# Will this change to a Trainium2 kernel pass its check?

The kernel runs 3 model parts in a row (qformer, siglip, santa) on the 8 cores of one Trainium2 chip. It is written with Tile and Bass and kept as a source tree under src/, which a build step joins into one file. The check builds it, runs it in the instruction-level simulator with the race detector on, and compares the outputs with a reference. The source before the change passes.

## The change

~~~diff
--- a/src/santa/layer.py
+++ b/src/santa/layer.py
@@ -12,18 +12,18 @@
     return gate
 def columns(kit, plan, wires, pack, received):
     with section(kit, "santa_project") as s:
-        turned = attention.turn_keys(s, plan, (2, 3, 4, 5), (0, 1, 6, 7))
+        joined = project.join(s, plan, 6)
+        project.start(s, plan)
+        turned = attention.turn_keys(s, plan, (0, 1, 2), (0, 1, 7))
         keys = attention.keep_keys(s, plan, turned, "act")
-        joined = project.join(s, plan, 4)
-        pace(s, 6, 3)
-        project.start(s, plan)
+        pace(s, 5, 3)
         arrived = project.arrive(s, plan, pack, received)
         s.wait("pe", joined)
         sent = project.project(s, plan, arrived)
         s.keep([sent], plan.sent)
-        s.banks(keys, 0, 1, 6, 7)
+        s.banks(keys, 0, 1, 7)
         s.banks([sent], 2, 3)
-        s.banks([joined], 4)
+        s.banks([joined], 6)
         s.rest(received, plan.hT, plan.w, plan.b, plan.k, plan.kT, pack.cols)
         s.rest(kit.consts.eye, kit.consts.ones)
     wires.post("qkv", [scatter(plan.received[:, :, :], plan.sent[:, :], "R (S b) n -> S b R n")])
@@ -32,16 +32,18 @@
     with section(kit, "santa_attention") as s:
         s.gate(delay=LEAVE)
         attention.start_scores(s, plan)
-        pace(s, 5, 0)
+        turned = attention.turn_keys(s, plan, (3, 4, 5), (0, 1, 7))
+        keys = attention.keep_keys(s, plan, turned, "act")
+        pace(s, 3, 2)
         *ready, values = attention.spread(s, plan)
         warm(s, 2, 0)
-        scored = attention.scores(s, plan, ready)
+        scored = attention.scores(s, plan, [*ready, *keys])
         exps, last, mixed = attention.attend(s, plan, scored, values)
         s.keep([mixed], plan.mix)
-        s.banks([mixed], 0, 3, 4)
+        s.banks([mixed], 0, 1, 3, 4)
         s.banks([exps[1]], 5, 6)
         s.banks([last], 7)
-        s.rest(plan.received, plan.q, plan.k_row, plan.kT, plan.v, plan.p, plan.pT, plan.own, plan.far)
+        s.rest(plan.received, plan.q, plan.k, plan.k_row, plan.kT, plan.v, plan.p, plan.pT, plan.own, plan.far)
         s.rest(*plan.soft.tensors, kit.consts.eye)
     wires.post("mix", [gather(plan.all_mix[:, :, :], plan.mix[:, :], ROWS)])
 def finish(kit, plan, wires, x):
--- a/src/santa/loads.py
+++ b/src/santa/loads.py
@@ -2,13 +2,14 @@
 from src.santa import config as c
 def source(kit, plan):
     ins = kit.ins
+    tiles = [ins["santa_" + name].rearrange("(k p) n -> k (p n)", p=128) for name in ("w_k", "w_v")]
+    spots = [plan.w_kv[i * c.TILES : (i + 1) * c.TILES, :] for i in range(2)]
+    yield "w_kv of santa", plan.w_kv, [*zip(spots, tiles)]
+    yield "w_q of santa", plan.w, [(plan.w[:, :, 0 : c.COLS], ins["santa_w_q"].rearrange("(k p) n -> p k n", p=128))]
     k, v = (ins[f"santa_{name}_past"][:, 0, :, :] for name in "kv")
     yield "k of santa", plan.k, [(plan.k[:, :, :, :], k.rearrange("(m i) (p j) e -> (i p) m j e", i=2, j=5))]
     pairs, rest = v[:, 0:256, :].rearrange("b (p j) e -> p b j e", j=2), v[:, 256:320, :].rearrange("b s e -> s b e")
     yield "v of santa", plan.v, [(plan.v[:, :, 0:2, :], pairs), (plan.v[0:64, :, 2, :], rest)]
-    tiles = [ins["santa_" + name].rearrange("(k p) n -> k (p n)", p=128) for name in ("w_k", "w_v")]
-    yield "w_kv of santa", plan.w_kv, [(plan.w_kv[:, i, :], tile) for i, tile in enumerate(tiles)]
-    yield "w_q of santa", plan.w, [(plan.w[:, :, 0 : c.COLS], ins["santa_w_q"].rearrange("(k p) n -> p k n", p=128))]
     yield by_rows("w_o of santa", plan.w_o, ins["santa_w_o"])
 def late_vectors(kit, pack):
     for name in ("g_a", "b_a"):
--- a/src/santa/plan.py
+++ b/src/santa/plan.py
@@ -7,7 +7,6 @@
         lay = kit.line_up
         for name, tensor in {
             **lay("a4", {"t_w": bf(128, c.TILES, c.COLS + 2 * c.THIN)}),
-            **lay("a2", {"w_kv": bf(c.TILES, 2, 128 * c.THIN)}),
             **lay("a3", {"t_k": bf(128, 6, 5, 128), "t_v": bf(128, c.BLOCK, 3, 128)}),
             **lay("act", {"t_kT": bf(128, c.BLOCK, c.KEYS), "t_w_o": bf(128, c.TILES, c.COLS)}),
             **lay("kv", {"t_hT": bf(128, c.TILES, c.ROWS), "t_q": bf(128, c.BLOCK, 32), "k_row": bf(c.BLOCK, 128)}),
@@ -24,6 +23,7 @@
                 },
                 at=22080,
             ),
+            **lay("out", {"w_kv": bf(2 * c.TILES, 128 * c.THIN)}),
             **lay("out", {"t_all_y2": bf(c.ROWS, 8, c.COLS)}),
         }.items():
             setattr(self, name.removeprefix("t_"), tensor)
--- a/src/santa/project.py
+++ b/src/santa/project.py
@@ -4,11 +4,11 @@
     out, n = s.kit.f32(2)[: c.ROWS, : c.COLS + 2 * c.THIN], c.ROWS
     s.op("pe", (), s.kit.pe.matmul, out, s.kit.consts.ones[:, :n], plan.b[:, :], start=True, stop=False)
 def turn_kv(s, plan, bank):
-    spots = s.kit.bf16(bank)[:, : 2 * c.THIN * c.TILES].rearrange("p (i n k) -> p i n k", i=2, n=c.THIN)
-    return flips(s, [(spots[:, i, n, :], plan.w_kv[:, i, n :: c.THIN]) for i in range(2) for n in range(c.THIN)])
+    spots = s.kit.bf16(bank)[:, : 2 * c.THIN * c.TILES].rearrange("p (n i) -> p n i", n=c.THIN)
+    return flips(s, [(spots[:, n, :], plan.w_kv[:, n :: c.THIN]) for n in range(c.THIN)])
 def join(s, plan, bank):
-    turned = s.kit.bf16(bank)[:, : 2 * c.THIN * c.TILES].rearrange("p (n k) -> p k n", k=c.TILES)
-    return copy(s, "dve", plan.w[:, :, c.COLS :], turned)
+    turned = s.kit.bf16(bank)[:, : 2 * c.THIN * c.TILES].rearrange("p (n i k) -> p k i n", i=2, k=c.TILES)
+    return copy(s, "dve", plan.w[:, :, c.COLS :].rearrange("p k (i n) -> p k i n", i=2), turned)
 def arrive(s, plan, pack, received):
     grouped = received[:, 0:6, :].rearrange("p R (k r) -> p k R r", k=c.ONCE_TILES)
     marks = []
--- a/src/siglip/layer.py
+++ b/src/siglip/layer.py
@@ -1,7 +1,6 @@
 from src.common.exchange import gather, scatter
 from src.common.matmul import pace, preload, touch
 from src.common.order import LEAVE, section
-from src.santa import attention as keys_ahead
 from src.santa import config as after
 from src.santa import project
 from src.siglip import attention, close, fold, mlp
@@ -27,7 +26,7 @@
     wires.post("mix3", [scatter(plan.all_a[:, :, :], plan.mix_a[:, :, :], "R p S n -> S p R n"), thin])
 def feed_forward(kit, plan, wires, stream, all_y0):
     rows, sums, banks = (5, 6, 7), (3, 4, 2), (6, 7, 0, 1, 5)
-    stream.batch("v of santa", kit.lines.opened + 1)
+    stream.batch("w_q of santa", kit.lines.opened + 1)
     with section(kit, "siglip_feed_forward") as s:
         s.gate(delay=LEAVE)
         preload(s, kit.ACT.Gelu_apprx_tanh)
@@ -56,29 +55,26 @@
         s.rest(kit.consts.eye, kit.consts.power, kit.consts.eye4, kit.consts.ones, kit.consts.ones4, kit.consts.zeros)
     wires.post("parts3", [scatter(plan.parts[:, :], plan.part[:, :], "R (S r) n -> S (R r) n")])
 def hand_over(kit, plan, wires, stream, next_plan, gate):
-    stream.batch("w_q of santa", gate)
+    stream.batch("k of santa", gate)
     with section(kit, "siglip_fold") as s:
         preload(s, kit.ACT.Exp)
-        turned = keys_ahead.turn_keys(s, next_plan, (0, 1), (6, 7))
-        pace(s, 6, 0)
+        weights = project.turn_kv(s, next_plan, 6)
+        pace(s, 8, 0)
         summed, rows = fold.rows(s, plan, (3, 4, 2))
         s.keep(summed[2:], plan.parts)
-        pace(s, 2, 1)
-        s.wait("pe", *rows)
-        weights = project.turn_kv(s, next_plan, 4)
-        pace(s, 2, 1)
-        keys = keys_ahead.keep_keys(s, next_plan, turned, "act")
+        pace(s, 10, 1)
         done = fold.hand_over(s, plan, 5, after.EPS, rows)
         s.keep([done], plan.xn3T)
         s.keep(rows, plan.y1)
-        s.banks(rows, 3, 2)
-        s.banks([*rows, weights], 4)
+        s.banks(rows, 3, 2, 4)
+        s.banks([weights], 6)
         s.banks([done], 5)
-        s.banks(keys, 6, 7)
-        s.rest(plan.y1, plan.wide, next_plan.k, next_plan.kT, next_plan.w_kv, *plan.stats.tensors[:4])
+        s.rest(plan.y1, plan.wide, next_plan.w_kv, *plan.stats.tensors[:4])
         s.rest(kit.consts.fold, kit.consts.eye, kit.consts.power)
     wires.post("xn3", [gather(plan.all_xn3T[:, :, :], plan.xn3T[:, :], "R p n -> S p R n")])
+    stream.batch("v of santa", kit.lines.opened + 1)
     with section(kit, "siglip_widen") as s:
+        s.gate(delay=LEAVE)
         s.keep([fold.widen(s, plan)], plan.y1_wide, plan.y1)
     wires.post("cols3", [scatter(plan.x2_cols[:, :], plan.y1_wide[:, :], "R r (S n) -> S (R r) n")])
 def rows_out(kit, plan, wires):
~~~

## Review

The diff moves w_kv in src/santa/plan.py from the "a2" line to the "out" line, directly before all_y2, and gives it a new shape. Starting from that hunk: which tensors stand beside w_kv, and which offsets are given there?

~~~text
$ cat -n src/santa/plan.py | sed -n '1,60p'
1	from src.common.arena import BF16, F32
2	from src.common.softmax import Soft
3	from src.santa import config as c
4	class Plan:
5	    def __init__(self, kit, vec_at):
6	        bf = lambda *shape: (list(shape), BF16)
7	        lay = kit.line_up
8	        for name, tensor in {
9	            **lay("a4", {"t_w": bf(128, c.TILES, c.COLS + 2 * c.THIN)}),
10	            **lay("a2", {"w_kv": bf(c.TILES, 2, 128 * c.THIN)}),
11	            **lay("a3", {"t_k": bf(128, 6, 5, 128), "t_v": bf(128, c.BLOCK, 3, 128)}),
12	            **lay("act", {"t_kT": bf(128, c.BLOCK, c.KEYS), "t_w_o": bf(128, c.TILES, c.COLS)}),
13	            **lay("kv", {"t_hT": bf(128, c.TILES, c.ROWS), "t_q": bf(128, c.BLOCK, 32), "k_row": bf(c.BLOCK, 128)}),
14	            **lay("row", {"t_p": bf(128, 2, c.KEYS), "t_pT": bf(128, 3, c.BLOCK * c.HEADS)}),
15	            **lay("row", {"far": bf(2, 6, c.KEYS)}, at=7168),
16	            **lay(
17	                "wire",
18	                {
19	                    "t_sent": bf(c.ROWS, c.COLS + 2 * c.THIN),
20	                    "received": bf(c.BLOCK, 8, c.COLS + 2 * c.THIN),
21	                    "t_mix": bf(128, c.HEADS * c.BLOCK),
22	                    "t_all_mix": bf(128, 8, c.HEADS * c.BLOCK),
23	                    "t_y2": bf(c.ROWS, c.COLS),
24	                },
25	                at=22080,
26	            ),
27	            **lay("out", {"t_all_y2": bf(c.ROWS, 8, c.COLS)}),
28	        }.items():
29	            setattr(self, name.removeprefix("t_"), tensor)
30	        rows = {"t_b": bf(1, c.COLS + 2 * c.THIN), "t_b_o": bf(1, c.COLS)}
31	        rows |= {"own": bf(2, 32), "own32": ([2, 32], F32)}
32	        self.b, self.b_o, self.own, self.own32 = lay("vec", rows, vec_at).values()
33	        self.soft = Soft(kit, "sa", "vec", vec_at + 2048, 128, 2)
34	    def posts(self, before):
35	        return {
36	            "y1": [before.all_y1[:, :, :, :]],
37	            "qkv": [self.received[:, :, :]],
38	            "mix": [self.all_mix[:, :, :]],
39	            "y2": [self.all_y2[:, :, :]],
40	        }
41	def constants(s, plan):
42	    pool = s.kit.pool
43	    own = plan.own32[:, :].rearrange("p (j g) -> p j g", j=2)
44	    blank = s.op("pool", (), pool.memset, own, 0.0)
45	    select = {"out": own, "in_": own, "compare_op": s.kit.ALU.not_equal, "fill": 1.0, "base": 0}
46	    made = s.op("pool", [blank], pool.affine_select, **select, pattern=[[-1, 2], [0, 16]], channel_multiplier=1)
47	    done = s.op("pool", [made], pool.tensor_copy, plan.own[:, :], plan.own32[:, :])
48	    s.keep([done], plan.own, plan.own32)
49	def distances(s, plan):
50	    pool, new = s.kit.pool, plan.far[:, :, c.PAST :]
51	    s.op("pool", (), pool.memset, plan.far[:, :, : c.PAST], 0.0)
52	    blank = s.op("pool", (), pool.memset, new, c.FAR)
53	    select = {"out": new, "in_": new, "compare_op": s.kit.ALU.not_equal, "fill": 0.0, "base": 0}
54	    select |= {"pattern": [[2, 6], [-1, c.BLOCK]], "channel_multiplier": 1}
55	    s.keep([s.op("pool", [blank], pool.affine_select, **select)], plan.far)
~~~

The printed lines show line_up placing w_kv on "a2" before and "out" after, next to all_y2, with no offset given on those two lines. Following lay = kit.line_up at line 7: where is line_up defined, and which tensors share "out"?

~~~text
$ grep -rnE 'line_up|lay\(|"out"|ARENA|def place|"a4"|"wire"' src
src/common/norm.py:10:        self.tensors = list(kit.line_up(zone, {f"{name}_{k}": f32(n) for k, n in sizes}, at).values())
src/common/kit.py:15:        self.place, self.line_up = self.arena.place, self.arena.line_up
src/common/arena.py:11:    "a4": 9216,
src/common/arena.py:14:    "wire": 33792,
src/common/arena.py:15:    "out": 4096,
src/common/arena.py:33:    def place(self, name, zone, at, shape, dtype=BF16):
src/common/arena.py:40:    def line_up(self, zone, items, at=0):
src/common/consts.py:7:        at = kit.line_up(
src/common/softmax.py:8:        placed = kit.line_up(zone, {f"{name}_{k}": ([rows, n], F32) for k in ("nb", "sm", "rc")}, at)
src/qformer/plan.py:8:        lay = kit.line_up
src/qformer/plan.py:9:        for name, tensor in lay(
src/qformer/plan.py:30:        wide = list(lay("act", wide, at=3 * c.DIM * 2).values())
src/qformer/plan.py:34:        self.memT, self.w_2, self.v_2 = lay("a1", after).values()
src/qformer/plan.py:35:        self.w_ck, self.w_cv, self.w_o, self.w_co = lay(
src/qformer/plan.py:44:        self.w_up, self.w_down = lay("a3", {"w_up": bf(128, c.TILES, c.HIDDEN), "w_down": bf(128, c.TILES, c.DIM)}).values()
src/qformer/plan.py:45:        self.ck_a, self.ck_b, self.cv = lay(
src/qformer/plan.py:48:        self.w_cq, self.mixT, self.xn, self.x1T, self.x2T, self.hid, self.cq_a, self.cq_b = lay(
src/qformer/plan.py:61:        self.rows, self.wide = lay("act", {"rows0": ([32, c.DIM], F32), "wide0": bf(32, c.DIM)}, at=12288).values()
src/qformer/plan.py:66:        placed = kit.line_up(
src/qformer/plan.py:67:            "wire",
src/qformer/plan.py:100:        for name, tensor in kit.line_up("vec", items, at).items():
src/santa/plan.py:7:        lay = kit.line_up
src/santa/plan.py:9:            **lay("a4", {"t_w": bf(128, c.TILES, c.COLS + 2 * c.THIN)}),
src/santa/plan.py:10:            **lay("a2", {"w_kv": bf(c.TILES, 2, 128 * c.THIN)}),
src/santa/plan.py:11:            **lay("a3", {"t_k": bf(128, 6, 5, 128), "t_v": bf(128, c.BLOCK, 3, 128)}),
src/santa/plan.py:12:            **lay("act", {"t_kT": bf(128, c.BLOCK, c.KEYS), "t_w_o": bf(128, c.TILES, c.COLS)}),
src/santa/plan.py:13:            **lay("kv", {"t_hT": bf(128, c.TILES, c.ROWS), "t_q": bf(128, c.BLOCK, 32), "k_row": bf(c.BLOCK, 128)}),
src/santa/plan.py:14:            **lay("row", {"t_p": bf(128, 2, c.KEYS), "t_pT": bf(128, 3, c.BLOCK * c.HEADS)}),
src/santa/plan.py:15:            **lay("row", {"far": bf(2, 6, c.KEYS)}, at=7168),
src/santa/plan.py:16:            **lay(
src/santa/plan.py:17:                "wire",
src/santa/plan.py:27:            **lay("out", {"t_all_y2": bf(c.ROWS, 8, c.COLS)}),
src/santa/plan.py:32:        self.b, self.b_o, self.own, self.own32 = lay("vec", rows, vec_at).values()
src/santa/plan.py:45:    select = {"out": own, "in_": own, "compare_op": s.kit.ALU.not_equal, "fill": 1.0, "base": 0}
src/santa/plan.py:53:    select = {"out": new, "in_": new, "compare_op": s.kit.ALU.not_equal, "fill": 0.0, "base": 0}
src/build.py:181:    def place(name):
src/siglip/plan.py:9:        lay = kit.line_up
src/siglip/plan.py:11:            **lay("a4", {f"w_{n}": bf(128, c.TILES, c.COLS) for n in "qkv"}),
src/siglip/plan.py:12:            **lay("a2", {"s_w_o": bf(128, 8, c.DIM), "w_thin": bf(128, c.DIM)}),
src/siglip/plan.py:13:            **lay("a1", {"s_w_up": bf(128, c.TILES, c.HIDDEN)}),
(47 lines in all)
~~~

The grep shows zone "out" sized 4096 at src/common/arena.py line 15 and line_up at line 40; seven of 47 lines were cut, so whether siglip/plan.py uses "out" is not yet shown. How does line_up assign offsets, and does anything there record or check tensors sharing a zone?

~~~text
$ cat -n src/common/arena.py | sed -n '1,60p'
1	from concourse import mybir
2	BF16, F32 = mybir.dt.bfloat16, mybir.dt.float32
3	ZONES = {
4	    "const": 5120,
5	    "vec": 26624,
6	    "act": 21760,
7	    "a0": 22528,
8	    "a1": 22528,
9	    "a2": 26880,
10	    "a3": 18432,
11	    "a4": 9216,
12	    "kv": 7168,
13	    "row": 11264,
14	    "wire": 33792,
15	    "out": 4096,
16	}
17	BANKS = ((0, 1), (2,), (3,), (4, 5), (6, 7))
18	class Arena:
19	    def __init__(self, nc, slab):
20	        self.nc, self.base, self.at = nc, slab, {}
21	        offset = 0
22	        for name, size in ZONES.items():
23	            self.at[name] = (offset, size)
24	            offset += size
25	        self.size = offset
26	        self.banks = {}
27	        for group in BANKS:
28	            name = "bank" + "".join(map(str, group))
29	            self.banks |= dict.fromkeys(group, nc.alloc_psum_tensor(name, [128, 512 * len(group)], F32))
30	    @staticmethod
31	    def total():
32	        return sum(ZONES.values())
33	    def place(self, name, zone, at, shape, dtype=BF16):
34	        start, size = self.at[zone]
35	        need = mybir.dt.size(dtype)
36	        for n in shape[1:]:
37	            need *= n
38	        assert at % 32 == 0 and at + need <= size, (name, zone, at, need, size)
39	        return self.nc.alloc_sbuf_tensor_at(name, list(shape), dtype, offset=self.base + start + at)
40	    def line_up(self, zone, items, at=0):
41	        placed = {}
42	        for name, (shape, dtype) in items.items():
43	            placed[name] = self.place(name, zone, at, shape, dtype)
44	            need = mybir.dt.size(dtype)
45	            for n in shape[1:]:
46	                need *= n
47	            at += (need + 31) // 32 * 32
48	        return placed
49	    def f32(self, bank):
50	        first = next(group[0] for group in BANKS if bank in group)
51	        return self.banks[bank][:, (bank - first) * 512 : (bank - first + 1) * 512]
52	    def bf16(self, bank):
53	        return self.f32(bank).bitcast(BF16)
54	    def wide(self, bank):
55	        assert any(len(group) == 2 and group[0] == bank for group in BANKS)
56	        return self.banks[bank][:, :]
~~~

line_up starts each call at the offset given, 0 by default, and nothing compares calls, so w_kv and all_y2 both start at byte 0 of "out". Following the layer.py hunks: what order of sections, batches, banks, keeps and rests surrounds turn_keys and all_y2?

~~~text
$ cat -n src/santa/layer.py | sed -n '1,75p'
1	from src.common.exchange import gather, scatter
2	from src.common.matmul import pace, touch, warm
3	from src.common.order import LEAVE, section
4	from src.santa import attention, close, project
5	from src.santa.plan import distances
6	ROWS = "R p n -> S p R n"
7	def prepare(kit, plan):
8	    with section(kit, "santa_prepare") as s:
9	        gate = s.gate(delay=LEAVE)
10	        s.keep([s.op("pool", (), kit.pool.memset, plan.q[:, :, :], 0.0)], plan.q)
11	        distances(s, plan)
12	    return gate
13	def columns(kit, plan, wires, pack, received):
14	    with section(kit, "santa_project") as s:
15	        turned = attention.turn_keys(s, plan, (2, 3, 4, 5), (0, 1, 6, 7))
16	        keys = attention.keep_keys(s, plan, turned, "act")
17	        joined = project.join(s, plan, 4)
18	        pace(s, 6, 3)
19	        project.start(s, plan)
20	        arrived = project.arrive(s, plan, pack, received)
21	        s.wait("pe", joined)
22	        sent = project.project(s, plan, arrived)
23	        s.keep([sent], plan.sent)
24	        s.banks(keys, 0, 1, 6, 7)
25	        s.banks([sent], 2, 3)
26	        s.banks([joined], 4)
27	        s.rest(received, plan.hT, plan.w, plan.b, plan.k, plan.kT, pack.cols)
28	        s.rest(kit.consts.eye, kit.consts.ones)
29	    wires.post("qkv", [scatter(plan.received[:, :, :], plan.sent[:, :], "R (S b) n -> S b R n")])
30	def attend(kit, plan, wires, stream):
31	    stream.batch("w_o of santa", kit.lines.opened + 1)
32	    with section(kit, "santa_attention") as s:
33	        s.gate(delay=LEAVE)
34	        attention.start_scores(s, plan)
35	        pace(s, 5, 0)
36	        *ready, values = attention.spread(s, plan)
37	        warm(s, 2, 0)
38	        scored = attention.scores(s, plan, ready)
39	        exps, last, mixed = attention.attend(s, plan, scored, values)
40	        s.keep([mixed], plan.mix)
41	        s.banks([mixed], 0, 3, 4)
42	        s.banks([exps[1]], 5, 6)
43	        s.banks([last], 7)
44	        s.rest(plan.received, plan.q, plan.k_row, plan.kT, plan.v, plan.p, plan.pT, plan.own, plan.far)
45	        s.rest(*plan.soft.tensors, kit.consts.eye)
46	    wires.post("mix", [gather(plan.all_mix[:, :, :], plan.mix[:, :], ROWS)])
47	def finish(kit, plan, wires, x):
48	    with section(kit, "santa_close") as s:
49	        warm(s, 2, 2)
50	        close.residual(s, plan, x)
51	        touch(s, 2, plan.w_o[:, 15, :])
52	        pace(s, 8, 2)
53	        done = close.project(s, plan)
54	        s.keep([done], plan.y2)
55	        s.banks([done], 1, 2)
56	        s.rest(x, plan.all_mix, plan.w_o, plan.b_o, kit.consts.eye, kit.consts.ones)
57	    wires.to_first("y2", lambda rank: [(plan.all_y2[:, rank, :], plan.y2[:, :])])
58	def output(kit, plan):
59	    kit.sp.dma_start(kit.outs[2][:, :].rearrange("p (R n) -> p R n", R=8), plan.all_y2[:, :, :])
~~~

Line 57 fills all_y2 on the first core and line 59 reads it, so a w_kv in "out" would have to be dead by then; the santa sections hand banks on at lines 24-26, 41-43 and 55. Following turn_keys, keep_keys and scores in the diff: which banks, engines and waits do they use in src/santa/attention.py?

~~~text
$ cat -n src/santa/attention.py | sed -n '1,80p'
1	from src.common.matmul import chain, copy, flips, warm
2	from src.common.softmax import expo, inverse, peak, share
3	from src.santa import config as c
4	LAST = slice(0, c.KEYS - 256)
5	NEW = slice(64, 64 + c.BLOCK)
6	def turn_keys(s, plan, pairs, banks):
7	    turned = []
8	    for m, number in zip(pairs, banks):
9	        bank = s.kit.bf16(number)[:, : 5 * 128]
10	        done = flips(s, [(bank[:, j * 128 : (j + 1) * 128], plan.k[:, m, j, :]) for j in range(5)])
11	        turned.append((m, bank.rearrange("p (j i n) -> p i n j", j=5, i=2), done))
12	    return turned
13	def keep_keys(s, plan, turned, engine):
14	    marks = []
15	    for m, bank, done in turned:
16	        for i in range(2):
17	            out = plan.kT[:, 2 * m + i, : c.PAST].rearrange("p (n j) -> p n j", j=5)
18	            mark = copy(s, engine, out, bank[:, i, :, :], [done])
19	        marks.append(mark)
20	    return marks
21	def spread(s, plan):
22	    kit, thin = s.kit, c.THIN
23	    part = lambda at: plan.received[:, :, c.COLS + at : c.COLS + at + thin]
24	    row = copy(s, "act", plan.k_row[:, :].rearrange("p (R n) -> p R n", R=8), part(0))
25	    values = part(thin).unsqueeze(1).to_broadcast([c.BLOCK, c.BLOCK, 8, thin])
26	    v_out = copy(s, "act", plan.v[NEW, :, 2, :].rearrange("p b (R n) -> p b R n", R=8), values)
27	    heads = kit.bf16(3)[:, : c.HEADS * c.BLOCK]
28	    own = [plan.received[:, g // 2, g % 2 * 128 : g % 2 * 128 + 128] for g in range(c.HEADS)]
29	    flipped = flips(s, [(heads[:, g * c.BLOCK : (g + 1) * c.BLOCK], query) for g, query in enumerate(own)])
30	    turned = kit.bf16(4)[:, : c.BLOCK]
31	    key = flips(s, [(turned, plan.k_row[:, :])], [row])
32	    by_pair = heads.rearrange("p (g m i) -> p i m g", g=c.HEADS, i=2)
33	    for i in range(2):
34	        q_out = copy(s, "dve", plan.q[:, i::2, 16 * i : 16 * i + 16], by_pair[:, i, :, :], [flipped], scale=c.SCALE)
35	    k_out = copy(s, "dve", plan.kT[:, :, c.PAST :], turned.unsqueeze(1).to_broadcast([128, c.BLOCK, c.BLOCK]), [key])
36	    return q_out, k_out, v_out
37	def regions(kit):
38	    return [kit.f32((5, 6)[m // 4])[m % 4 * 32 : m % 4 * 32 + 32, : c.KEYS] for m in range(6)]
39	def start_scores(s, plan):
40	    for m, out in enumerate(regions(s.kit)):
41	        chain(s, out, [(plan.own[:, :], plan.far[:, m, :])], stop=False)
42	def scores(s, plan, spread_marks):
43	    kit, marks = s.kit, []
44	    s.wait("pe", *spread_marks)
45	    for m, out in enumerate(regions(kit)):
46	        marks.append(chain(s, out, [(plan.q[:, b, :], plan.kT[:, b, :]) for b in (2 * m, 2 * m + 1)], start=False))
47	    return marks[3], marks[5]
48	def attend(s, plan, scored, values):
49	    kit, soft = s.kit, plan.soft
50	    turned = kit.bf16(7)[:, : 3 * 192].rearrange("p (j n) -> p j n", j=3)
51	    parts = ((0, slice(0, 128)), (1, slice(0, 64)))
52	    at = [kit.f32((5, 6)[n])[rows, : c.KEYS] for n, rows in parts]
53	    warm(s, 3, 0)
54	    tops = [peak(s, soft, slice(n, n + 1), at[n], [scored[n]], rows) for n, rows in parts]
55	    exps = [expo(s, soft, n, plan.p[rows, n, :], at[n], [tops[n]], rows=rows) for n, rows in parts]
56	    for n, rows in parts:
57	        p = plan.p[rows, n, :]
58	        done = inverse(s, soft, slice(n, n + 1), [exps[n]], rows)
59	        shared = share(s, "dve", soft, n, p, [done], rows)
60	        cols = slice(128 * n, 128 * n + rows.stop)
61	        moves = [(turned[:, j, cols], p[:, j:256:2]) for j in range(2)]
62	        flipped = flips(s, [*moves, (turned[LAST, 2, cols], p[:, 256 : c.KEYS])], [shared])
63	    warm(s, 2, 0)
64	    first = copy(s, "dve", plan.pT[:, 0:2, :], turned[:, 0:2, :], [flipped])
65	    last = copy(s, "dve", plan.pT[LAST, 2, :], turned[LAST, 2, :])
66	    out = kit.f32(0)[:, : 12 * 16]
67	    s.wait("pe", last, values)
68	    for b in range(c.BLOCK):
69	        cols = slice(16 * b, 16 * b + 16)
70	        for j, rows in ((0, slice(0, 128)), (1, slice(0, 128)), (2, LAST)):
71	            ins = kit.pe.matmul(out[:, cols], plan.v[rows, b, j, :], plan.pT[rows, j, cols], start=j == 0, stop=j == 2)
72	    mixed = s.mark("pe", ins)
73	    return exps, last, copy(s, "dve", plan.mix[:, :], out, [mixed])
~~~

turn_keys fills the given banks on PE, keep_keys copies them to kT on act, and scores waits on PE for the marks handed in; bank 7 serves attend at line 50. Following the import of section and LEAVE from src/common/order.py: what do banks, keep, rest, gate and wait make later sections wait for?

~~~text
$ cat -n src/common/order.py | sed -n '1,80p'
1	from contextlib import contextmanager
2	ENGINES = ("pe", "act", "dve", "pool")
3	RING = 8
4	LEAVE = 2400
5	VECTORS = 3
6	class Lines:
7	    def __init__(self, tc):
8	        names = [*ENGINES, *(f"load{k}" for k in range(RING)), *(f"vec{k}" for k in range(VECTORS))]
9	        self.semaphores = {name: tc.alloc_semaphore(name) for name in names}
10	        self.gate, self.opened = tc.alloc_semaphore("gate"), 0
11	def whole(tensor):
12	    return tensor[tuple(slice(None) for _ in tensor.shape)]
13	class Section:
14	    def __init__(self, kit, lines, done):
15	        self.kit, self.lines, self.done = kit, lines, done
16	        self.count, self.reached, self.first, self.fixed = {}, {}, None, {}
17	        self.engines = {"pe": kit.pe, "act": kit.act, "dve": kit.dve, "pool": kit.pool, "sp": kit.sp}
18	    def mark(self, line, ins, by=1):
19	        ins.then_inc(self.lines[line], by)
20	        self.count[line] = self.count.get(line, 0) + by
21	        self.first = self.first or (line, self.count[line])
22	        return line, self.count[line]
23	    def wait(self, engine, *marks):
24	        for mark in marks:
25	            line, n = mark
26	            if self.reached.get((engine, line), 0) < n:
27	                self.engines[engine].wait_ge(self.lines[line], n)
28	                self.reached[engine, line] = n
29	    def op(self, engine, after, call, *args, **kwargs):
30	        self.wait(engine, *after)
31	        return self.mark(engine, call(*args, **kwargs))
32	    def gate(self, *marks, delay=0):
33	        self.wait("pool", *marks)
34	        lines = self.kit.lines
35	        self.kit.pool.nop(**({"cycle_cnt": delay} if delay else {})).then_inc(lines.gate, 1)
36	        lines.opened += 1
37	        return lines.opened
38	    def keep(self, marks, *tensors):
39	        for t in tensors:
40	            if id(t) in self.kit.fixed:
41	                self.fixed[id(t)] = t
42	        for line, n in marks:
43	            more = [whole(t) for t in tensors if id(t) not in self.fixed]
44	            self.done.setdefault((self.lines[line], n), []).extend(more)
45	    def rest(self, *tensors):
46	        self.keep([*self.count.items()], *tensors)
47	    def banks(self, marks, *numbers):
48	        self.keep(marks, *(self.kit.arena.banks[k] for k in numbers))
49	@contextmanager
50	def section(kit, name):
51	    done = {}
52	    with kit.tc.tile_critical(name=name, done=done):
53	        s = Section(kit, kit.lines.semaphores, done)
54	        yield s
55	        s.rest()
56	        if s.fixed:
57	            line, n = s.first
58	            done.setdefault((s.lines[line], n), []).extend(whole(t) for t in s.fixed.values())
~~~

Order.py shows tile_critical receiving entries from marks to tensors; marks count per section. Open hazards: bytes of "out" shared by w_kv, all_y2 and any other tenant; w, k and w_kv loads at other gates; banks 0, 1, 2, 6, 7. From the diff's batch, w_kv and hand_over names: which lines place, load, call and read these?

~~~text
$ grep -rnE 'lay\("out"|line_up\("out"|zone="out"|"out",|w_kv|\.batch\(|def batch|all_y[012]\b|hand_over\(|columns\(|output\(|def source|\.source\(' src
src/schedule.py:38:        stream.batch("w_ck", flight=5)
src/schedule.py:46:        qformer.hand_over(kit, one, wires, stream)
src/schedule.py:51:        qformer.output(kit, one, wires)
src/schedule.py:52:        siglip.feed_forward(kit, two, wires, stream, one.all_y0)
src/schedule.py:54:        siglip.hand_over(kit, two, wires, stream, three, gate)
src/schedule.py:57:        santa.columns(kit, three, wires, two.pack, two.all_xn3T)
src/schedule.py:60:        siglip.output(kit, two, wires)
src/schedule.py:63:        santa.output(kit, three)
src/schedule.py:81:        blank = s.op("pool", [built], kit.pool.memset, three.all_y2[:, :, :], 0.0)
src/schedule.py:82:        s.keep([blank], three.all_y2)
src/common/norm.py:43:    moves = [(turned[:, t * rows : (t + 1) * rows], normed[:, columns(t)]) for t in range(tiles)]
src/common/stream.py:5:    def batch(self, until, gate=None, flight=RING):
src/common/matmul.py:18:def columns(s, bank, pieces, out):
src/qformer/selfattn.py:24:    def columns(out, w, cols, x, **more):
src/qformer/selfattn.py:26:    k_a_done = columns(k_a, plan.w_k, A, plan.xsT, each=[turned[0]] * 3 + [turned[1]] * 3)
src/qformer/selfattn.py:27:    k_b_done = columns(k_b, plan.w_k, B, plan.xsT)
src/qformer/selfattn.py:29:    columns(q[:, 0:128], plan.w_q, A, plan.xqT, after=[xq])
src/qformer/selfattn.py:30:    q_done = columns(q[LOW, 128:256], plan.w_q, B, plan.xqT)
src/qformer/layer.py:20:        columns = columns()
src/qformer/layer.py:34:def source_rows(kit, plan, stream):
src/qformer/layer.py:49:    stream.batch("w_cq", gate)
src/qformer/layer.py:53:    stream.batch("vec2", kit.lines.opened + 1)
src/qformer/layer.py:113:    stream.batch("w_up", gate)
src/qformer/layer.py:127:    stream.batch("w_v of siglip", kit.lines.opened + 1)
src/qformer/layer.py:159:def hand_over(kit, plan, wires, stream):
src/qformer/layer.py:161:    stream.batch("w_o a of siglip", kit.lines.opened + 1)
src/qformer/layer.py:168:        done = fold.hand_over(s, plan, 0, after.EPS, after.dims, rows)
src/qformer/layer.py:177:    stream.batch("w_up a of siglip", gate)
src/qformer/layer.py:179:    wires.post("y0", [gather(plan.all_y0[:, :, :], plan.y0[:, :], "R (t r) n -> S (R r) t n", t=2)])
src/qformer/layer.py:180:def output(kit, plan, wires):
src/qformer/layer.py:181:    wires.store_on_first(kit.outs[0][:, :].rearrange("(t p) n -> p t n", t=2), plan.all_y0[:, :, :])
src/qformer/plan.py:78:                "all_y0": bf(128, 2, c.DIM),
src/qformer/fold.py:19:def hand_over(s, plan, bank, eps, columns, rows):
src/qformer/scalars.py:12:    done = columns(s, bank, heads(plan.b_q, plan.b_k, plan.b_v), plan.cols_self)("dve")
src/qformer/scalars.py:17:    evacuate = columns(s, bank, [*norm(plan.g_a, plan.b_a), *heads(*rows, at=12)], plan.cols_a)
src/qformer/scalars.py:24:    done = columns(s, bank, norm(plan.g_c, plan.b_c), plan.cols_c)("act")
src/qformer/loads.py:7:def source(kit, plan):
src/santa/layer.py:13:def columns(kit, plan, wires, pack, received):
src/santa/layer.py:31:    stream.batch("w_o of santa", kit.lines.opened + 1)
src/santa/layer.py:57:    wires.to_first("y2", lambda rank: [(plan.all_y2[:, rank, :], plan.y2[:, :])])
(66 lines in all)
~~~

The grep shows src/schedule.py lines 81-82 zeroing all_y2 with a pool memset and keeping it, yet line 59 of layer.py reads all_y2 through sp with no rank test printed; no second "out" tenant appeared in the 40 lines shown. When does that memset run against the w_kv load, and who runs santa.output?

~~~text
$ cat -n src/schedule.py | sed -n '22,90p'
22	from src.siglip.loads import late_vectors as siglip_vectors
23	from src.siglip.loads import rows as siglip_rows
24	from src.siglip.loads import source as siglip_source
25	from src.siglip.plan import Plan as SiglipPlan
26	def run(tc, ins, outs):
27	    with tc.nc.sbuf_tensor("slab", [128, Arena.total()], mybir.dt.uint8), tc.manual_schedule():
28	        kit = Kit(tc, ins, outs, tc.nc.sbuf_base - Arena.total())
29	        kit.consts = Consts(kit)
30	        one = QformerPlan(kit)
31	        two = SiglipPlan(kit, one.end)
32	        three = SantaPlan(kit, two.end)
33	        loads = [*qformer_source(kit, one), *siglip_source(kit, two), *santa_source(kit, three)]
34	        vectors = [*qformer_vectors(kit, one, two.pack), *siglip_vectors(kit, two), *santa_vectors(kit, two.pack)]
35	        stream = Stream(kit, between(loads, vectors, "w_co"))
36	        wires = Exchange(kit, one.posts())
37	        start(kit, one, two, three)
38	        stream.batch("w_ck", flight=5)
39	        qformer.self_attention(kit, one, wires)
40	        qformer.source_rows(kit, one, stream)
41	        qformer.first_close(kit, one, wires, stream)
42	        qformer.cross_start(kit, one, wires, stream)
43	        qformer.cross_attention(kit, one, wires)
44	        plain([*siglip_rows(kit, two), *santa_rows(kit, three)], kit)
45	        qformer.feed_forward(kit, one, wires, stream, two.pack)
46	        qformer.hand_over(kit, one, wires, stream)
47	        wires.close()
48	        wires = Exchange(kit, two.posts(one))
49	        qformer.rows_out(kit, one, wires)
50	        siglip.attend(kit, two, wires, one.all_xn0T)
51	        qformer.output(kit, one, wires)
52	        siglip.feed_forward(kit, two, wires, stream, one.all_y0)
53	        gate = santa.prepare(kit, three)
54	        siglip.hand_over(kit, two, wires, stream, three, gate)
55	        wires.close()
56	        wires = Exchange(kit, three.posts(two))
57	        santa.columns(kit, three, wires, two.pack, two.all_xn3T)
58	        siglip.rows_out(kit, two, wires)
59	        santa.attend(kit, three, wires, stream)
60	        siglip.output(kit, two, wires)
61	        santa.finish(kit, three, wires, two.x2_cols)
62	        wires.close()
63	        santa.output(kit, three)
64	def between(loads, vectors, name):
65	    at = [load[0] for load in loads].index(name) + 1
66	    return [*loads[:at], ("vec2", None, vectors), *loads[at:]]
67	def plain(loads, kit):
68	    assert len(loads) == 6
69	    for _, dst, src in loads:
70	        kit.sp.dma_start(dst, src)
71	def start(kit, one, two, three):
72	    with section(kit, "start") as s:
73	        zeros = kit.consts.fill(s)
74	        kit.read_half("dve")
75	        read = s.op("dve", (), kit.dve.memset, three.own32[:, ds(kit.half["dve"], 1)], 0.0)
76	        for line, loads in zip(("vec0", "vec1"), early_vectors(kit, one)):
77	            small(s, line, "act", loads)
78	        built = kit.consts.build(s)
79	        preload(s, kit.ACT.Exp, [zeros])
80	        two.pack.clear(s)
81	        blank = s.op("pool", [built], kit.pool.memset, three.all_y2[:, :, :], 0.0)
82	        s.keep([blank], three.all_y2)
83	        s.wait("pool", read)
84	        santa_constants(s, three)
85	    kit.fixed = {id(t) for t in kit.consts.read_only}
~~~

Lines 81-82 zero all_y2 once in start, and lines 61-63 close with santa.output. Following wires.to_first("y2") from layer.py line 57 and Exchange at line 56: how does to_first fill all_y2, and on which cores?

~~~text
$ grep -rnE '.*' src/common/exchange.py
1:from concourse import mybir
2:from concourse.libnrt import PhysicalAddress, get_dma_mask_from_physical, logical_to_physical_core_id
3:from src.common.mesh import CORES
4:GROUP = [list(range(CORES))]
5:NODE = 128
6:class Exchange:
7:    def __init__(self, kit, posts):
8:        self.kit, self.posts = kit, posts
9:        shared = [ap for aps in posts.values() for ap in aps]
10:        self.context = kit.tc.collective(replica_groups=GROUP, shared_outs=shared, sems=len(posts))
11:        self.cc = self.context.__enter__()
12:        self.slots = dict(zip(posts, self.cc.sems, strict=True))
13:    def post(self, name, sends):
14:        total = 0
15:        for kind, dst, src, pattern, sizes in sends:
16:            form = {kind: pattern, "sizes": sizes}
17:            total += self.cc.remote_dma_broadcast_einops(dst, src, remote_sem=self.slots[name], **form)
18:        self.cc.wait_inc(self.slots[name], total, acquire=list(self.posts[name]))
19:    def swap(self, name, sends):
20:        for arm in self.kit.tc.SwitchCoreId([mybir.EngineType.Pool], n=NODE):
21:            route = self.route(arm.logical, arm.logical ^ 1)
22:            for dst, src in sends:
23:                self.cc.remote_dma(dst, src, remote_sem=self.slots[name], **route)
24:            total = len(sends) * engines(route)
25:        self.cc.wait_inc(self.slots[name], total, acquire=list(self.posts[name]))
26:    def to_first(self, name, sends):
27:        slot = self.slots[name]
28:        for arm in self.kit.tc.SwitchCoreId([mybir.EngineType.Pool], n=NODE):
29:            rank = arm.logical % CORES
30:            for dst, src in sends(rank):
31:                self.cc.remote_dma(dst, src, remote_sem=slot, **self.route(arm.logical, arm.logical - rank))
32:            if rank == 0:
33:                total = sum(len(sends(r)) * engines(self.route(r, 0)) for r in range(CORES))
34:                self.cc.wait_inc(slot, total, acquire=list(self.posts[name]))
35:    def store_on_first(self, dst, src):
36:        for arm in self.kit.tc.SwitchCoreId([mybir.EngineType.SP], n=NODE):
37:            if arm.logical % CORES == 0:
38:                self.kit.sp.dma_start(dst, src)
39:    @staticmethod
40:    def route(here, there):
(52 lines in all)
~~~

to_first writes into all_y2 of rank 0 and waits there alone, so cores of other ranks keep what "out" held before santa.output reads it; w_kv now comes after the memset there. Following acquire and shared_outs at lines 10 and 34: where does lib decide a read of unwritten or overwritten tensor bytes?

~~~text
$ grep -rnE 'uninit|never written|not written|unwritten|stale|overlap.*(tensor|alloc)|no longer (own|hold)|clobber|another tensor|released (tensor|tile)|read.*(before|without).*writ' lib/concourse
(library or docs, not printed)
~~~

The lib grep pointed to lib/concourse/timeline_sim.py, where line 176 sets check_uninitialized_reads to True by default; it printed no rule for bytes another tensor overwrote. Which page in docs states how the simulator or Tile treats a tensor read after a different tensor was written over its bytes?

~~~text
$ grep -rnE 'uninitiali[sz]ed|another tensor|other tensor|same bytes|never written|alloc_sbuf_tensor_at|manual_schedule|tile_critical|shared_outs' docs
(library or docs, not printed)
~~~

The docs pointed to programming-models/02-tile.md lines 140-160, but the lines did not show whether a read of foreign bytes fails. That decides santa.output on ranks other than 0: does lib tie written bytes to one tensor when checking reads?

~~~text
$ grep -rnE 'check_uninit|uninitiali[sz]ed|another tensor|other tensor'"'"'s|different tensor|through another|(reads?|reading) .*(alias|overwritten|reused|recycled)|other alias|an alias|mark_uninit|poison' lib/concourse
(library or docs, not printed)
~~~

The lib grep pointed to poison filling in lib/concourse/bass_interp.py, lines 1276 to 1322, but the lines did not show whether written bytes stay tied to one tensor; that rule remains open. The order of the loads and any siglip tenants of "out" were not read either. Does santa.output on the other ranks read all_y2 bytes that w_kv has taken?

## Verdict

1. The change moves w_kv from a2 to out, loads it in the batch that feed_forward queues, and moves k, turn_keys and bank numbers. Transposed columns (n i k) in turn_kv match the new order in join.
2. Shared bytes: arena.py lines 40-48 start a line_up call at offset 0 unless it is given another, so w_kv and all_y2 share out from its first byte.
3. Before: schedule.py lines 81-82 zero all_y2 on each core. Exchange.to_first sends y2 to rank 0 and waits there alone. santa.output (layer.py line 59) reads all_y2 with no rank test, so the other ranks read those zeros.
4. Now: the w_kv load comes after that memset, and neither to_first nor the rest of santa.finish writes all_y2 on ranks 1 to 7. They read bytes last written as w_kv. Rank 0 is refilled after hand_over has used w_kv.
5. Bank 7: scores waits for the key marks on PE before attend refills it (attention.py lines 44 and 62). Those lines close that reuse.
6. Still open: the stream's gates, the release of a3 and a4, any siglip tenants of out, and the simulator's rule for foreign bytes. Order alone would not restore the zeros. The stale read on ranks 1 to 7 weighs most; it likely fires as a bad read.

Forecast: bad read.

## The check

~~~text
tile_stack_qformer_siglip_santa.py: 40 modules, 1878 lines
E   concourse.bass_interp.WorkerFailure: Worker process crashed during simulation: 2 (exit code 1), 3 (exit code 1), 4 (exit code 1), 5 (exit code 1), 6 (exit code 1), 7 (exit code 1), 8 (exit code 1)
E   Worker 2 raised RuntimeError: Attempt to read data for sbuf tensor timed_kernel/t_all_y2_246 (id: 157) accessed memory that's potentially conflicting with
E     - timed_kernel/w_kv_245 (debug: Some(OpDebugInfo(OpDebugInfoData { op_name: None, tensorizer_id: None, filename: Some("tile_stack_qformer_siglip_santa.py"), lineno: Some(61), bass_funcname: Some("common_arena__Arena.place"), kernel_name: Some("test_tile_stack_qformer_siglip_santa:timed_kernel"), 
E    [len(self.mem_ids) = 164]
E   caused by RuntimeError: in instruction I-3144: OpDebugInfo(OpDebugInfoData { op_name: None, tensorizer_id: None, filename: Some("tile_stack_qformer_siglip_santa.py"), lineno: Some(1545), bass_funcname: Some("santa_layer__output"), kernel_name: Some("test_tile_stack_qformer_siglip_santa:timed_kernel"), 
E   (The other workers' errors are in this exception's `raised`, and on stderr.)
1 failed
~~~

## Finding the cause

Worker 2 failed in santa_layer__output: a read of all_y2 met bytes last written through w_kv, and worker 1, rank 0, is not in the list. Following store_on_first in src/common/exchange.py, seen at lines 35-38: which outputs are stored on rank 0 alone, and where else is all_y2 named?

~~~text
$ grep -rnE 'store_on_first|kit\.outs|all_y2|to_first|SwitchCoreId' src
src/schedule.py:81:        blank = s.op("pool", [built], kit.pool.memset, three.all_y2[:, :, :], 0.0)
src/schedule.py:82:        s.keep([blank], three.all_y2)
src/common/exchange.py:20:        for arm in self.kit.tc.SwitchCoreId([mybir.EngineType.Pool], n=NODE):
src/common/exchange.py:26:    def to_first(self, name, sends):
src/common/exchange.py:28:        for arm in self.kit.tc.SwitchCoreId([mybir.EngineType.Pool], n=NODE):
src/common/exchange.py:35:    def store_on_first(self, dst, src):
src/common/exchange.py:36:        for arm in self.kit.tc.SwitchCoreId([mybir.EngineType.SP], n=NODE):
src/qformer/layer.py:181:    wires.store_on_first(kit.outs[0][:, :].rearrange("(t p) n -> p t n", t=2), plan.all_y0[:, :, :])
src/santa/layer.py:59:    wires.to_first("y2", lambda rank: [(plan.all_y2[:, rank, :], plan.y2[:, :])])
src/santa/layer.py:61:    kit.sp.dma_start(kit.outs[2][:, :].rearrange("p (R n) -> p R n", R=8), plan.all_y2[:, :, :])
src/santa/plan.py:27:            **lay("out", {"t_all_y2": bf(c.ROWS, 8, c.COLS)}),
src/santa/plan.py:39:            "y2": [self.all_y2[:, :, :]],
src/siglip/layer.py:82:    wires.to_first("y1", lambda rank: [(plan.all_y1[t, rank, :, :], plan.y1[halves[t], :]) for t in range(2)])
src/siglip/layer.py:84:    wires.store_on_first(kit.outs[1][:, :], plan.all_y1[:, :, :, :].rearrange("t R r n -> (t R r) n"))
~~~

The check output names all_y2 and w_kv for worker 2 and lists workers 2 to 8 as crashed, while the lines printed so far do not show what the check expects of outputs on ranks other than 0. Following the failing output in check.log: does any other tensor appear?

~~~text
$ grep -rnE 'potentially conflicting|accessed memory|expected|assert|compare|rank|outs?\[|w_kv_245 \(' check.log
17:RuntimeError: in instruction I-3144: OpDebugInfo(OpDebugInfoData { op_name: None, tensorizer_id: None, filename: Some("tile_stack_qformer_siglip_santa.py"), lineno: Some(1545), bass_funcname: Some("santa_layer__output"), kernel_name: Some("test_tile_stack_qformer_siglip_santa:timed
33:RuntimeError: Attempt to read data for sbuf tensor timed_kernel/t_all_y2_246 (id: 157) accessed memory that's potentially conflicting with
37:RuntimeError: in instruction I-3144: OpDebugInfo(OpDebugInfoData { op_name: None, tensorizer_id: None, filename: Some("tile_stack_qformer_siglip_santa.py"), lineno: Some(1545), bass_funcname: Some("santa_layer__output"), kernel_name: Some("test_tile_stack_qformer_siglip_santa:timed
53:RuntimeError: Attempt to read data for sbuf tensor timed_kernel/t_all_y2_246 (id: 157) accessed memory that's potentially conflicting with
57:RuntimeError: in instruction I-3144: OpDebugInfo(OpDebugInfoData { op_name: None, tensorizer_id: None, filename: Some("tile_stack_qformer_siglip_santa.py"), lineno: Some(1545), bass_funcname: Some("santa_layer__output"), kernel_name: Some("test_tile_stack_qformer_siglip_santa:timed
73:RuntimeError: Attempt to read data for sbuf tensor timed_kernel/t_all_y2_246 (id: 157) accessed memory that's potentially conflicting with
77:RuntimeError: in instruction I-3144: OpDebugInfo(OpDebugInfoData { op_name: None, tensorizer_id: None, filename: Some("tile_stack_qformer_siglip_santa.py"), lineno: Some(1545), bass_funcname: Some("santa_layer__output"), kernel_name: Some("test_tile_stack_qformer_siglip_santa:timed
93:RuntimeError: Attempt to read data for sbuf tensor timed_kernel/t_all_y2_246 (id: 157) accessed memory that's potentially conflicting with
97:RuntimeError: in instruction I-3144: OpDebugInfo(OpDebugInfoData { op_name: None, tensorizer_id: None, filename: Some("tile_stack_qformer_siglip_santa.py"), lineno: Some(1545), bass_funcname: Some("santa_layer__output"), kernel_name: Some("test_tile_stack_qformer_siglip_santa:timed
113:RuntimeError: Attempt to read data for sbuf tensor timed_kernel/t_all_y2_246 (id: 157) accessed memory that's potentially conflicting with
117:RuntimeError: in instruction I-3144: OpDebugInfo(OpDebugInfoData { op_name: None, tensorizer_id: None, filename: Some("tile_stack_qformer_siglip_santa.py"), lineno: Some(1545), bass_funcname: Some("santa_layer__output"), kernel_name: Some("test_tile_stack_qformer_siglip_santa:time
133:RuntimeError: Attempt to read data for sbuf tensor timed_kernel/t_all_y2_246 (id: 157) accessed memory that's potentially conflicting with
[cut]
~~~

The grep shows qformer/layer.py line 181 and siglip/layer.py line 84 storing outputs 0 and 1 through store_on_first, whereas santa/layer.py line 61 stores output 2 on each core. Does closing an Exchange leave store_on_first usable, given santa.output comes after wires.close at schedule.py lines 62-63?

~~~text
$ cat -n src/common/exchange.py | sed -n '33,52p'
33	                total = sum(len(sends(r)) * engines(self.route(r, 0)) for r in range(CORES))
34	                self.cc.wait_inc(slot, total, acquire=list(self.posts[name]))
35	    def store_on_first(self, dst, src):
36	        for arm in self.kit.tc.SwitchCoreId([mybir.EngineType.SP], n=NODE):
37	            if arm.logical % CORES == 0:
38	                self.kit.sp.dma_start(dst, src)
39	    @staticmethod
40	    def route(here, there):
41	        source, target = logical_to_physical_core_id(here), logical_to_physical_core_id(there)
42	        address = PhysicalAddress.from_phys(target)
43	        mask = get_dma_mask_from_physical(source, target)
44	        return {"pid": address.pnc, "routing_id": address.rid, "dma_engine_mask": mask}
45	    def close(self):
46	        self.context.__exit__(None, None, None)
47	def engines(route):
48	    return bin(route["dma_engine_mask"]).count("1")
49	def gather(dst, src, pattern, **sizes):
50	    return "repeat", dst, src, pattern, sizes
51	def scatter(dst, src, pattern, **sizes):
52	    return "rearrange", dst, src, pattern, sizes
~~~

Lines 35-38 use self.kit alone, and close at lines 45-46 just leaves the context, so the method stays callable after it. Following wait_inc with acquire and SwitchCoreId: where does lib/concourse/tile.py describe accesses after the collective block and inside core switches?

~~~text
$ grep -rnE 'def wait_inc|def collective|def SwitchCoreId|acquire=|after the block|on exit|core switch|SwitchCoreId' lib/concourse/tile.py
(library or docs, not printed)
~~~

The grep pointed to lib/concourse/tile.py lines 727-800 for wait_inc and 2623-2659 for SwitchCoreId. Does wait_inc, inside the Pool arm that to_first uses, still order an access to all_y2 in another core switch on SP after the collective block has closed?

~~~text
$ cat -n lib/concourse/tile.py | sed -n '727,804p'
(library or docs, not printed)
~~~

SwitchCoreId was pointed to at lines 2623-2659 of lib/concourse/tile.py. What do those lines require of an arm on SP alone that reads a tensor and writes a kernel output?

~~~text
$ cat -n lib/concourse/tile.py | sed -n '2623,2700p'
(library or docs, not printed)
~~~

Outputs 0 and 1 already use store_on_first, with its switch on SP. Does storing output 2 through store_on_first remove the read on ranks 1 to 7 and leave everything else passing?

The message names a read of t_all_y2 in santa_layer__output that met bytes last written through w_kv. The change set it off by adding lay("out", w_kv) in src/santa/plan.py: line_up (arena.py lines 40-48) starts w_kv at offset 0 of out, the place of all_y2. On each core the memset at schedule.py lines 81-82 writes all_y2 in start; the later w_kv load overwrites bytes of it. Exchange.to_first (exchange.py lines 26-34) then writes all_y2 on rank 0 only, yet santa/layer.py line 61 reads it on each core. Ranks 1 to 7 therefore read w_kv bytes as all_y2. Outputs 0 and 1 are stored on rank 0 alone, through store_on_first (qformer/layer.py line 181, siglip/layer.py line 84).

~~~diff
--- a/src/santa/layer.py
+++ b/src/santa/layer.py
@@ -57,6 +57,6 @@
         s.banks([done], 1, 2)
         s.rest(x, plan.all_mix, plan.w_o, plan.b_o, kit.consts.eye, kit.consts.ones)
     wires.to_first("y2", lambda rank: [(plan.all_y2[:, rank, :], plan.y2[:, :])])
-def output(kit, plan):
-    kit.sp.dma_start(kit.outs[2][:, :].rearrange("p (R n) -> p R n", R=8), plan.all_y2[:, :, :])
+def output(kit, plan, wires):
+    wires.store_on_first(kit.outs[2][:, :].rearrange("p (R n) -> p R n", R=8), plan.all_y2[:, :, :])
 
--- a/src/schedule.py
+++ b/src/schedule.py
@@ -60,7 +60,7 @@
         siglip.output(kit, two, wires)
         santa.finish(kit, three, wires, two.x2_cols)
         wires.close()
-        santa.output(kit, three)
+        santa.output(kit, three, wires)
 def between(loads, vectors, name):
     at = [load[0] for load in loads].index(name) + 1
     return [*loads[:at], ("vec2", None, vectors), *loads[at:]]
~~~

The check likely passes: the SP arm of rank 0 alone reads all_y2 after the y2 arrivals, and ranks 1 to 7 no longer read w_kv bytes through it. w_kv keeps its place in out and its early load. The chief doubt is a fault that the stopped run hid.

~~~text
tile_stack_qformer_siglip_santa.py: 40 modules, 1878 lines
Relative error of output 0 in the simulator: 4.840e-03
Relative error of output 1 in the simulator: 5.902e-03
Relative error of output 2 in the simulator: 6.665e-03
1 passed
~~~

The fix was run again with one part left out at a time (lines of the changed kernel):
- src/santa/layer.py:60: needed; without it: E   TypeError: santa_layer__output() takes 2 positional arguments but 3 were given
- src/schedule.py:63: needed; without it: E   TypeError: santa_layer__output() missing 1 required positional argument: 'wires'

## Why

The change put w_kv into zone out in src/santa/plan.py, where line_up starts both w_kv and all_y2 at offset 0. The start section in src/schedule.py zeroes all_y2, and the w_kv load later writes over bytes of it. to_first sends y2 into all_y2 of rank 0 alone, but santa.output read all_y2 on each core. The check named t_all_y2 and w_kv for worker 2, in santa_layer__output, and workers 2 to 8 crashed. With store_on_first in santa.output the kernel passed, w_kv still in out. Leaving out either edit gave a TypeError, so those runs do not isolate the mechanism further.

In these runs, reading all_y2 on each rank held before w_kv shared its bytes and failed once it did, and the kernel passed when only rank 0, which y2 refills, read it.

Read before the verdict: src/santa/plan.py:1-60, src/common/arena.py:1-60, src/santa/layer.py:1-75, src/santa/attention.py:1-80, src/common/order.py:1-80, src/schedule.py:22-90.
